# Will this change to a Trainium2 kernel pass its check?

The kernel runs 3 model parts in a row (beit, qwen317, starcoder3) on the 8 cores of one Trainium2 chip. It is written with Tile and Bass and kept as a source tree under src/, which a build step joins into one file. The check builds it, runs it in the instruction-level simulator with the race detector on, and compares the outputs with a reference. The source before the change passes.

## The change

~~~diff
--- a/src/qwen317/gate_up.py
+++ b/src/qwen317/gate_up.py
@@ -9,10 +9,9 @@
 def emit(k, j, half, g, w):
     groups.begin(k, g)
     k.pe.wait_ge(k.s["uf"], w + 1)
-    before = (lambda kt: [stream.need(k, load) for load in W_GU[kt // 4 * 6 : kt // 4 * 6 + 6]]) if j == 0 and half == 0 else None
-    ps, c = groups.pair(k, g), slice(half * HALF, half * HALF + HALF)
-    weights = (k["q_wg"], k["q_wu"])
-    groups.tokens(k, [ps[:, 0:HALF], ps[:, 512 : 512 + HALF]], lambda kt: k[f"qc{j}"][:, kt, :], lambda kt, n: weights[n][:, kt, c], KT, True, before)
+    before = (lambda kt: [stream.need(k, W_GU[half * 8 + kt // 4 * 2 + n]) for n in range(2)]) if j == 0 else None
+    ps, weights = groups.pair(k, g), (k[f"q_wg{half}"], k[f"q_wu{half}"])
+    groups.tokens(k, [ps[:, 0:HALF], ps[:, 512 : 512 + HALF]], lambda kt: k[f"qc{j}"][:, kt, :], lambda kt, n: weights[n][:, kt, :], KT, True, before)
     sem, value = groups.free(g)
     after(k.act.activation(out=k["qsil"][:, half, :], in_=ps[:, 0:HALF], func=ACTF.Silu), k.s["mm"], g + 1).then_inc(k.s[sem], 1)
     i = k.dve.tensor_tensor(out=k["qhid"][:, half, :], in0=ps[:, 512 : 512 + HALF], in1=k["qsil"][:, half, :], op=ALU.mult)
--- a/src/qwen317/plan.py
+++ b/src/qwen317/plan.py
@@ -14,7 +14,7 @@
 def place(k):
     arena.place(k, ATTEND, arena.WC, arena.WD)
     arena.place(k, [("q_wqkv", (128, KT, 512), BF), ("q_wo", (128, HEADS, 2048), BF)], arena.WB, arena.WC)
-    arena.place(k, [("q_wg", (128, KT, HID), BF), ("q_wu", (128, KT, HID), BF)], arena.WD, arena.OWN)
+    arena.place(k, [(f"q_w{n}{half}", (128, KT, HALF), BF) for half in range(2) for n in "gu"], arena.WD, arena.OWN)
     arena.place(k, [("q_wdn", (128, KH, 2048), BF)], arena.WB, arena.WC)
     at = arena.place(k, FFN, arena.LIVE + 8 * arena.KIB, arena.END)
     arena.place(k, [("qsil", (128, 2, HALF), BF)], at, arena.END)
@@ -28,10 +28,13 @@
         out += stream.blocks(k["q_wqkv"][:, :, at : at + w], weight(k, name), KT, step, w)
     return out + stream.blocks(k["q_wo"], weight(k, "o"), HEADS, HEADS, D, 512)
 def loads_ffn(k, guards):
-    gate, up = (stream.blocks(k[dst], weight(k, name), KT, 4, HID) for dst, name in (("q_wg", "gate"), ("q_wu", "up")))
-    both = [x for n in range(0, len(gate), 3) for x in gate[n : n + 3] + up[n : n + 3]]
+    both = []
+    for half in range(2):
+        c = slice(half * HALF, half * HALF + HALF)
+        gate, up = (stream.blocks(k[f"q_w{n}{half}"], weight(k, name)[:, :, c], KT, 4, HALF, HALF) for n, name in (("g", "gate"), ("u", "up")))
+        both += [x for pair in zip(gate, up) for x in pair]
     return stream.guarded(both + stream.blocks(k["q_wdn"], weight(k, "down"), KH, KH, D), guards)
 def weight(k, name):
     return k.ins["qwen317_w_" + name].rearrange("(k p) n -> p k n", p=128)
-W_QKV, W_O, W_GU, W_DN, W_END = range(12, 20), range(20, 24), range(24, 48), range(48, 56), 56
+W_QKV, W_O, W_GU, W_DN, W_END = range(12, 20), range(20, 24), range(24, 40), range(40, 48), 48
 
--- a/src/schedule.py
+++ b/src/schedule.py
@@ -28,10 +28,10 @@
     k.pool.sem_inc(k.s["d." + name], 1)
 def body(k):
     first = setup.first_loads(k)
-    first = stream.issue(k, first, beit.loads(k)[4:] + qwen.loads(k), 4)
+    first = stream.issue(k, first, beit.loads(k)[4:] + qwen.loads(k), 6)
     setup.later_loads(k)
-    first = stream.issue(k, first, qwen.loads_ffn(k, {0: [("a.op", 5), ("x.q1", 16)], 24: [("mm", 17), ("x.qf1", 16)]}), 3)
-    stream.issue(k, first, star.loads(k, {0: [("mm", 22)], 18: [("mm", 26), ("x.s3g1", 16)]}), 3)
+    first = stream.issue(k, first, qwen.loads_ffn(k, {0: [("a.op", 5), ("x.q1", 16)], 16: [("mm", 17), ("x.qf1", 16)]}), 4)
+    stream.issue(k, first, star.loads(k, {0: [("mm", 23)], 26: [("mm", 26)]}), 5)
     consts.emit(k)
     beit_qkv(k)
     tables.emit(k)
@@ -175,15 +175,15 @@
     gate_up.emit(k, 0, 0, 18, 6)
     up.emit(k, 4, 19, 7)
     gate_up.rows(k, 1)
-    gate_up.emit(k, 0, 1, 20, 6)
+    gate_up.emit(k, 1, 0, 20, 8)
     up.turn_hidden(k, 4, 19, 18)
     gate_up.turn_hidden(k, 0, 0, 18, 19)
     down.emit(k, 4, 21, 18, 13)
-    gate_up.emit(k, 1, 0, 22, 8)
-    gate_up.turn_hidden(k, 0, 1, 20, 20)
-    q_down.emit(k, 0, 0, 23, 20, 14)
-    q_down.emit(k, 0, 1, 24, 20, 15)
-    gate_up.turn_hidden(k, 1, 0, 22, 21)
+    gate_up.emit(k, 0, 1, 22, 6)
+    gate_up.turn_hidden(k, 1, 0, 20, 20)
+    gate_up.turn_hidden(k, 0, 1, 22, 21)
+    q_down.emit(k, 0, 0, 23, 21, 14)
+    q_down.emit(k, 0, 1, 24, 21, 15)
     for n in (2, 3):
         out.total(k, n, n + 6, False)
         out.collect(k, n, n + 6)
--- a/src/setup.py
+++ b/src/setup.py
@@ -22,6 +22,9 @@
 def first_loads(k):
     vectors.load_columns(k, k.act)
     vectors.load_rows(k, k.act, QKV_ROWS, "c.row")
+    vectors.load_head_gains(k, k.act)
+    tables.load(k, k.act)
+    vectors.load_gains(k, k.act, "beit", "c.vec")
     ln_in.load(k, k.sp, range(TILES))
     weights = beit.loads(k)
     first = stream.issue(k, 0, weights[0:3], 6)
@@ -30,13 +33,10 @@
         src = bass.AP(tensor=row, offset=head * 1279, ap=[[1, 128], [1, 1152]])
         k.sp.dma_start(out=k["pb"][:, head, :], in_=src).then_inc(k.s["c.pb"], 16)
     first = stream.issue(k, first, weights[3:4], 6)
-    vectors.load_gains(k, k.sp, "beit", "c.vec")
-    vectors.load_head_gains(k, k.sp)
-    tables.load(k, k.sp)
     ln_in.load_owned(k, k.sp)
-    vectors.load_rows(k, k.sp, [n for n, _ in vectors.ROWS if n not in QKV_ROWS], "c.row2")
     return first
 def later_loads(k):
+    vectors.load_rows(k, k.sp, [n for n, _ in vectors.ROWS if n not in QKV_ROWS], "c.row2")
     for layer in ("qwen317", "starcoder3"):
         vectors.load_gains(k, k.sp, layer, "c.vec2")
 QKV_ROWS = ("beit_b_q", "beit_b_k", "beit_b_v")
--- a/src/starcoder3/down.py
+++ b/src/starcoder3/down.py
@@ -9,7 +9,7 @@
     k.pe.wait_ge(k.s["tb"], v + 1)
     ps = groups.pair(k, g)
     groups.tokens(k, [ps[:, 0:512], ps[:, 512:1024]], lambda kt: k["qhidT"][:, j, kt, :],
-                  lambda kt, n: k["s_wdn"][:, kt, h * 1024 + n * 512 : h * 1024 + n * 512 + 512], KH)
+                  lambda kt, n: k[f"s_wdn{h}"][:, kt, n * 512 : n * 512 + 512], KH)
     sem, value = groups.free(g)
     parts.pack(k, ps, ("mm", g + 1), sem, q)
     parts.send(k, (sem, value + 2), q, k[f"ss{j}"][:, :, h * 128 : h * 128 + 128], f"x.s3s{j}h{h}")
--- a/src/starcoder3/plan.py
+++ b/src/starcoder3/plan.py
@@ -5,7 +5,7 @@
 def place(k):
     arena.place(k, [("s_wup0", (128, SPLIT, HID), BF)], arena.WA, arena.WB)
     arena.place(k, [("s_wup1", (128, KT - SPLIT, HID), BF)], arena.WC, arena.WD)
-    arena.place(k, [("s_wdn", (128, 6, 3072), BF)], arena.WD, arena.OWN)
+    arena.place(k, [(f"s_wdn{h}", (128, KH, 1024), BF) for h in range(3)], arena.WD, arena.OWN)
     arena.place(k, [(f"sr{j}", (128, 8, 384), BF) for j in range(CHUNKS)], arena.AGX, arena.RSX)
     arena.place(k, [(f"ss{j}", (128, 8, 384), BF) for j in range(CHUNKS)], arena.RSX + 4 * arena.KIB, arena.PART)
     arena.place(k, [(f"sc{j}", (128, KT, 128), BF) for j in range(CHUNKS)], arena.LIVE, arena.LIVE + 12 * arena.KIB)
@@ -14,8 +14,9 @@
 def loads(k, guards):
     up, down = (k.ins["starcoder3_w_" + name].rearrange("(k p) n -> p k n", p=128) for name in ("up", "down"))
     head, tail = stream.blocks(k["s_wup0"], up[:, 0:SPLIT], SPLIT, 4, HID), stream.blocks(k["s_wup1"], up[:, SPLIT:KT], KT - SPLIT, 4, HID)
-    return stream.guarded(head + tail + stream.blocks(k["s_wdn"], down, KH, KH, D), guards)
+    thirds = [x for h in range(3) for x in stream.blocks(k[f"s_wdn{h}"], down[:, :, h * 1024 : h * 1024 + 1024], KH, KH, 1024)]
+    return stream.guarded(head + tail + thirds, guards)
 def up_rows(k, kt, c):
     return k["s_wup0"][:, kt, c] if kt < SPLIT else k["s_wup1"][:, kt - SPLIT, c]
-W_UP, W_DN = range(56, 74), range(74, 86)
+W_UP, W_DN = range(48, 66), range(66, 78)
 
~~~

## Review

The diff splits q_wg and q_wu into halves, swaps two gate_up calls in src/schedule.py and renumbers load guards. This look reads src/qwen317/plan.py around its hunks: where do the FFN tiles lie, and which loads does each index range name?

~~~text
$ cat -n src/qwen317/plan.py | sed -n '1,42p'
1	from src.common import arena, stream
2	from src.common.core import BF, F32
3	from src.qwen317.config import CHUNKS, D, HALF, HEADS, HID, KH, KT
4	TABLES = [("cos", (128, CHUNKS, 64), BF), ("sin", (128, CHUNKS, 64), BF), ("rot1", (128, CHUNKS, 384), BF), ("rot2", (128, CHUNKS, 384), BF)]
5	OWNED = [("qx2", (128, CHUNKS, 256), F32), ("y1", (128, CHUNKS, 256), BF)]
6	ATTEND = [
7	    ("qraw", (128, CHUNKS, 512), BF), ("qa", (128, CHUNKS, 384), BF), ("qb", (128, CHUNKS, 384), BF), ("qrow", (128, CHUNKS, 384), BF), ("qkT", (128, CHUNKS, 3, 128), BF),
8	    ("qpt", (128, 512), BF), ("qmixT", (128, 2, 256), BF),
9	    ("qsq", (128, 3, 128), BF), ("qsum", (128, CHUNKS, 2), F32), ("qrc", (128, CHUNKS, 2), F32), ("qss", (128, CHUNKS, 4), F32), ("qrs", (128, CHUNKS, 4), F32), ("qsc", (128, CHUNKS, 2), F32), ("qnm", (128, CHUNKS, 2), F32), ("qbi", (128, CHUNKS, 2), F32),
10	]
11	FFN = [("qc0", (128, KT, 128), BF), ("qc1", (128, KT, 128), BF), ("qhid", (128, 2, HALF), BF), ("qhidT", (128, 2, KH, 128), BF)]
12	SEMS = ("n.cs", "n.rot", "n.act", "n.dv", "n.pl", "n.ex", "n.pn")
13	FAR = ("x.q0", "x.q1", "x.qs0", "x.qs1", "x.qf0", "x.qf1", "x.y1")
14	def place(k):
15	    arena.place(k, ATTEND, arena.WC, arena.WD)
16	    arena.place(k, [("q_wqkv", (128, KT, 512), BF), ("q_wo", (128, HEADS, 2048), BF)], arena.WB, arena.WC)
17	    arena.place(k, [("q_wg", (128, KT, HID), BF), ("q_wu", (128, KT, HID), BF)], arena.WD, arena.OWN)
18	    arena.place(k, [("q_wdn", (128, KH, 2048), BF)], arena.WB, arena.WC)
19	    at = arena.place(k, FFN, arena.LIVE + 8 * arena.KIB, arena.END)
20	    arena.place(k, [("qsil", (128, 2, HALF), BF)], at, arena.END)
21	    arena.place(k, [("qp", (128, CHUNKS, HEADS, 256), BF)], arena.RSX + 14 * arena.KIB, arena.PART)
22	    arena.place(k, [(f"qr{j}", (128, 8, 256), BF) for j in range(CHUNKS)], arena.AGX + 10 * arena.KIB, arena.RSX)
23	    for j, at in ((0, 0), (1, 10)):
24	        arena.place(k, [(f"qs{j}", (128, 8, 256), BF)], arena.RSX + at * arena.KIB, arena.PART)
25	def loads(k):
26	    out = []
27	    for name, w, at, step in (("q", 256, 0, 4), ("k", 128, 256, 8), ("v", 128, 384, 8)):
28	        out += stream.blocks(k["q_wqkv"][:, :, at : at + w], weight(k, name), KT, step, w)
29	    return out + stream.blocks(k["q_wo"], weight(k, "o"), HEADS, HEADS, D, 512)
30	def loads_ffn(k, guards):
31	    gate, up = (stream.blocks(k[dst], weight(k, name), KT, 4, HID) for dst, name in (("q_wg", "gate"), ("q_wu", "up")))
32	    both = [x for n in range(0, len(gate), 3) for x in gate[n : n + 3] + up[n : n + 3]]
33	    return stream.guarded(both + stream.blocks(k["q_wdn"], weight(k, "down"), KH, KH, D), guards)
34	def weight(k, name):
35	    return k.ins["qwen317_w_" + name].rearrange("(k p) n -> p k n", p=128)
36	W_QKV, W_O, W_GU, W_DN, W_END = range(12, 20), range(20, 24), range(24, 48), range(48, 56), 56
~~~

FFN holds qhid as (128, 2, HALF) at line 11, qsil likewise at line 20, and lines 30-36 give the load order and ranges. The middle index of qhid in the diff is half, not j. This look, from the diff's hunk, asks what src/qwen317/gate_up.py waits on before it writes qhid and which reader turn_hidden is.

~~~text
$ cat -n src/qwen317/gate_up.py | sed -n '1,50p'
1	from src.common import groups, stream, turn, unfold
2	from src.common.core import ACTF, ALU
3	from src.common.order import after
4	from src.qwen317.config import HALF, KT
5	from src.qwen317.plan import W_GU
6	def rows(k, j):
7	    k.dve.wait_ge(k.s["mm"], QKV_GROUP[j] + 1)
8	    unfold.emit(k, k[f"qc{j}"][:], k[f"qr{j}"][:], KT, f"x.qf{j}", 16)
9	def emit(k, j, half, g, w):
10	    groups.begin(k, g)
11	    k.pe.wait_ge(k.s["uf"], w + 1)
12	    before = (lambda kt: [stream.need(k, load) for load in W_GU[kt // 4 * 6 : kt // 4 * 6 + 6]]) if j == 0 and half == 0 else None
13	    ps, c = groups.pair(k, g), slice(half * HALF, half * HALF + HALF)
14	    weights = (k["q_wg"], k["q_wu"])
15	    groups.tokens(k, [ps[:, 0:HALF], ps[:, 512 : 512 + HALF]], lambda kt: k[f"qc{j}"][:, kt, :], lambda kt, n: weights[n][:, kt, c], KT, True, before)
16	    sem, value = groups.free(g)
17	    after(k.act.activation(out=k["qsil"][:, half, :], in_=ps[:, 0:HALF], func=ACTF.Silu), k.s["mm"], g + 1).then_inc(k.s[sem], 1)
18	    i = k.dve.tensor_tensor(out=k["qhid"][:, half, :], in0=ps[:, 512 : 512 + HALF], in1=k["qsil"][:, half, :], op=ALU.mult)
19	    after(i, k.s[sem], value + 1).then_inc(k.s[sem], 1)
20	def turn_hidden(k, j, half, g, v):
21	    sem, value = groups.free(g)
22	    k.pe.wait_ge(k.s[sem], value + 2)
23	    turn.emit(k, v, k["qhidT"][:, j, half * 3 : half * 3 + 3, :].rearrange("p b t -> p (b t)"), k["qhid"][:, half, :], 3)
24	QKV_GROUP = (6, 8)
~~~

Line 18 writes qhid[:, half] on dve behind act alone, and line 23 turns it after a pe wait on groups.free; moving (1, 0) before turn_hidden(0, 0) may overwrite unread values. Other hazards: W_GU waits, moved loads, star guards, s_wdn thirds. This look takes the name groups.free from there: which semaphores do groups set and wait on?

~~~text
$ grep -rnE '^def |wait_ge|then_inc|return|after\(|range\(|transpose|tensor_copy' src/common/groups.py
3:def pair(k, g):
4:    return k.ps[g % 3]
5:def free(g):
6:    return RING[g % 3], 2 * (USED + g // 3)
7:def begin(k, g):
9:    k.pe.wait_ge(k.s[sem], value)
10:def tokens(k, outs, lhs, rhs, kt, first=True, before=None, steps=None):
11:    for i in steps or range(kt):
17:        last.then_inc(k.s["mm"], 1)
18:def add_row(k, out, row):
~~~

The earlier gate_up lines named turn.emit as the function that transposes qhid. This look reads src/common/turn.py whole: on which engine is the turned block copied out, and which earlier turn must be drained before a new one begins?

~~~text
$ cat -n src/common/turn.py | sed -n '1,40p'
1	from src.common import arena
2	from src.common.order import after
3	def transposes(k, v, src, blocks):
4	    k.pe.wait_ge(k.s["tb"], v)
5	    out = arena.turn_bank(k, blocks * 128)
6	    for b in range(blocks):
7	        i = k.pe.transpose(out[:, b * 128 : b * 128 + 128], src[:, b * 128 : b * 128 + 128], k["ident"][:])
8	    i.then_inc(k.s["tp"], 1)
9	def copy_out(k, v, dst, blocks, act=False):
10	    out = arena.turn_bank(k, blocks * 128)
11	    i = k.act.copy(out=dst, in_=out) if act else k.dve.tensor_copy(out=dst, in_=out)
12	    after(i, k.s["tp"], v + 1).then_inc(k.s["tb"], 1)
13	def emit(k, v, dst, src, blocks):
14	    transposes(k, v, src, blocks)
15	    copy_out(k, v, dst, blocks)
~~~

Turn v waits tb at v (line 4), and copy_out drains on dve, or act if asked (line 11); groups rotate three pairs. So the drain of turn 18 decides whether the qhid overwrite is ordered with turn 19. This look follows the diff's hunk in src/schedule.py: what stands around those calls?

~~~text
$ cat -n src/schedule.py | sed -n '145,220p'
145	    q_qkv.turn_rows(k, 0, 14)
146	    q_qkv.matmul(k, 1, 8, 5)
147	    q_scores.matmul(k, 0, 9, 14)
148	    q_qkv.rotate(k, 1, 8)
149	    q_scores.exp(k, 0, 9)
150	    q_mix.divide(k, 0, 9)
151	    q_qkv.scale(k, 1)
152	    q_mix.emit(k, 0, 15, 10)
153	    q_qkv.turn_rows(k, 1, 16)
154	    q_oproj.emit(k, 0, 0, 10, 11, 8)
155	    q_scores.matmul(k, 1, 12, 16)
156	    q_scores.exp(k, 1, 12)
157	    q_oproj.emit(k, 0, 1, 10, 13, 9)
158	    mid.total(k, 3, 5)
159	    q_mix.divide(k, 1, 12)
160	    q_mix.emit(k, 1, 17, 14)
161	    mid.mean(k, 3, 5)
162	    q_oproj.emit(k, 1, 0, 14, 15, 10)
163	    q_oproj.emit(k, 1, 1, 14, 16, 11)
164	    mid.gather(k, 3, 5, 2)
165	    down.emit(k, 3, 17, 13, 12)
166	    q_mid.total(k, 0, 6)
167	    q_mid.mean(k, 0, 6)
168	    q_mid.gather(k, 0, 6, 3)
169	    consts.table(k, ACTF.Silu)
170	    q_mid.total(k, 1, 7)
171	    q_mid.mean(k, 1, 7)
172	    q_mid.gather(k, 1, 7, 3)
173	    gate_up.rows(k, 0)
174	def qwen_ffn(k):
175	    gate_up.emit(k, 0, 0, 18, 6)
176	    up.emit(k, 4, 19, 7)
177	    gate_up.rows(k, 1)
178	    gate_up.emit(k, 0, 1, 20, 6)
179	    up.turn_hidden(k, 4, 19, 18)
180	    gate_up.turn_hidden(k, 0, 0, 18, 19)
181	    down.emit(k, 4, 21, 18, 13)
182	    gate_up.emit(k, 1, 0, 22, 8)
183	    gate_up.turn_hidden(k, 0, 1, 20, 20)
184	    q_down.emit(k, 0, 0, 23, 20, 14)
185	    q_down.emit(k, 0, 1, 24, 20, 15)
186	    gate_up.turn_hidden(k, 1, 0, 22, 21)
187	    for n in (2, 3):
188	        out.total(k, n, n + 6, False)
189	        out.collect(k, n, n + 6)
190	    gate_up.emit(k, 1, 1, 25, 8)
191	    q_out.total(k, 0, 10)
192	    s_in.stats(k, 0, 10)
193	    gate_up.turn_hidden(k, 1, 1, 25, 22)
194	    s_in.mean(k, 0, 10)
195	    q_down.emit(k, 1, 0, 26, 22, 16, range(0, 3))
196	    collected(k, "y0", "x.y0", 5)
197	    s_in.gather(k, 0, 10, 4)
198	    q_down.emit(k, 1, 0, 26, 22, 16, range(3, 6))
199	    q_down.emit(k, 1, 1, 27, 22, 17)
200	    q_out.collect(k, 0, 10)
201	def star_layer(k):
202	    q_out.total(k, 1, 11)
203	    s_in.stats(k, 1, 11)
204	    s_up.rows(k, 0)
205	    s_up.emit(k, 0, 28, 9, range(0, 8))
206	    s_in.mean(k, 1, 11)
207	    s_up.emit(k, 0, 28, 9, range(8, 16))
208	    s_in.gather(k, 1, 11, 4)
209	    q_out.collect(k, 1, 11)
210	    s_up.emit(k, 0, 28, 9, range(16, 24))
211	    s_up.rows(k, 1)
212	    s_up.emit(k, 1, 29, 10)
213	    s_up.turn_hidden(k, 0, 0, 28, 23)
214	    s_up.turn_hidden(k, 0, 1, 28, 24)
215	    for h in range(3):
216	        s_down.emit(k, 0, h, 30 + h, 24, 18 + h)
217	    s_up.turn_hidden(k, 1, 0, 29, 25)
218	    s_up.turn_hidden(k, 1, 1, 29, 26)
219	    collected(k, "y1", "x.y1", 4)
220	    s_down.emit(k, 1, 0, 33, 26, 21)
~~~

The earlier lines of src/common/turn.py left open which engine drains turn 18, issued by up.turn_hidden in the diff. This look greps the turn calls and the tb and uf semaphores over src: which engine does that function use, and which lines raise tb and uf?

~~~text
$ grep -rnE 'def turn_hidden|turn\.(emit|copy_out|transposes)|s\["(tb|uf)"\]|import .*\bup\b' src
src/starcoder3/down.py:9:    k.pe.wait_ge(k.s["tb"], v + 1)
src/starcoder3/up.py:15:        k.pe.wait_ge(k.s["uf"], w + 1)
src/starcoder3/up.py:23:def turn_hidden(k, j, half, g, v):
src/starcoder3/up.py:26:    turn.emit(k, v, k["qhidT"][:, j, half * 3 : half * 3 + 3, :].rearrange("p b t -> p (b t)"), k["shid"][:, j, half, :], 3)
src/qwen317/down.py:10:        k.pe.wait_ge(k.s["tb"], v + 1)
src/qwen317/mix.py:15:    pe.wait_ge(k.s["tb"], v)
src/qwen317/mix.py:22:    turn.copy_out(k, v, k["qpt"][:, 0 : n * 256], 2 * n)
src/qwen317/mix.py:24:    pe.wait_ge(k.s["tb"], v + 1)
src/qwen317/scores.py:8:    pe.wait_ge(k.s["tb"], v + 1)
src/qwen317/qkv.py:13:    k.pe.wait_ge(k.s["uf"], w + 1)
src/qwen317/qkv.py:43:    turn.emit(k, v, k["qkT"][:, j].rearrange("p h t -> p (h t)"), k["qrow"][:, j, :], 3)
src/qwen317/gate_up.py:11:    k.pe.wait_ge(k.s["uf"], w + 1)
src/qwen317/gate_up.py:20:def turn_hidden(k, j, half, g, v):
src/qwen317/gate_up.py:23:    turn.emit(k, v, k["qhidT"][:, j, half * 3 : half * 3 + 3, :].rearrange("p b t -> p (b t)"), k["qhid"][:, half, :], 3)
src/schedule.py:2:from src.beit import down, ln_in, mid, mix, oproj, out, plan as beit, qkv, scores, up
src/schedule.py:7:from src.starcoder3 import down as s_down, ln_in as s_in, out as s_out, plan as star, up as s_up
src/common/turn.py:4:    k.pe.wait_ge(k.s["tb"], v)
src/common/turn.py:12:    after(i, k.s["tp"], v + 1).then_inc(k.s["tb"], 1)
src/common/unfold.py:6:    after(i, k.s[recv], count).then_inc(k.s["uf"], 1)
src/beit/down.py:9:    k.pe.wait_ge(k.s["tb"], v + 1)
src/beit/mix.py:8:    turn.transposes(k, 2 * n + head, k["p"][:, n % 2, head, :], TILES)
src/beit/mix.py:9:    turn.copy_out(k, 2 * n + head, k["pt"][:, head, :], TILES, act=head == 1)
src/beit/mix.py:14:        pe.wait_ge(k.s["tb"], 2 * n + head + 1)
src/beit/up.py:17:    k.pe.wait_ge(k.s["uf"], w + 1)
src/beit/up.py:30:def turn_hidden(k, n, g, v):
src/beit/up.py:33:    turn.emit(k, v, k["hidT"][:, n % 2].rearrange("p b t -> p (b t)"), k["hid"][:, n % 2, :], KH)
~~~

The diff renumbers loads and changes the depth passed to stream.issue, so the rule behind need, issue, blocks and guarded must be known. This look takes the name stream from the diff: what does src/common/stream.py wait on and raise for each load?

~~~text
$ grep -rnE . src/common/stream.py
1:RING = 6
2:def alloc(k):
3:    for r in range(RING):
4:        k.s[f"w{r}"] = k.tc.alloc_semaphore(f"w{r}")
5:def issue(k, first, loads, depth):
6:    for n, (dst, src, guard) in enumerate(loads):
7:        load = first + n
8:        sem = k.s[f"w{load % RING}"]
9:        if load >= depth:
10:            k.sp.wait_ge(k.s[f"w{(load - depth) % RING}"], 16 * ((load - depth) // RING + 1))
11:        for name, value in guard or ():
12:            k.sp.wait_ge(k.s[name], value)
13:        k.sp.dma_start(out=dst, in_=src).then_inc(sem, 16)
14:    return first + len(loads)
15:def blocks(dst, src, kt, step, width, cut=256):
16:    return [(dst[:, a : a + step, c : min(c + cut, width)], src[:, a : a + step, c : min(c + cut, width)], None) for a in range(0, kt, step) for c in range(0, width, cut)]
17:def guarded(loads, guards):
18:    return [(dst, src, guards.get(n)) for n, (dst, src, _) in enumerate(loads)]
19:def need(k, load):
20:    k.pe.wait_ge(k.s[f"w{load % RING}"], 16 * (load // RING + 1))
~~~

Line 33 of src/beit/up.py drains turn 18 through turn.emit without act, so on dve, and src/common/stream.py raises a ring of six, awaited in order. The moved constant loads stay open. This look takes c.vec, c.row2 and tables.load from the diff's src/setup.py hunk: who raises and who awaits those semaphores, and to which totals?

~~~text
$ grep -rnE '"(c\.(vec|vec2|row|row2|hg|pb)|n\.cs|n\.rot|x\.s3g1)"|load_(gains|head_gains|rows|columns|owned)|tables\.load|def load|c\.[a-z0-9]+"' src
src/starcoder3/plan.py:4:FAR = ("x.s3g0", "x.s3g1", "x.s3s0h0", "x.s3s0h1", "x.s3s0h2", "x.s3s1h0", "x.s3s1h1", "x.s3s1h2", "x.y2c0", "x.y2c1")
src/starcoder3/plan.py:14:def loads(k, guards):
src/qwen317/tables.py:3:def load(k, queue):
src/qwen317/tables.py:5:        queue.dma_start(out=k[name][:], in_=k.ins["qwen317_" + name].rearrange("(c p) d -> p c d", p=128)).then_inc(k.s["n.cs"], 16)
src/qwen317/tables.py:7:    g, rot = k.pool, k.s["n.rot"]
src/qwen317/tables.py:8:    g.wait_ge(k.s["n.cs"], 32)
src/qwen317/tables.py:9:    g.wait_ge(k.s["c.gqk"], 32)
src/qwen317/plan.py:12:SEMS = ("n.cs", "n.rot", "n.act", "n.dv", "n.pl", "n.ex", "n.pn")
src/qwen317/plan.py:25:def loads(k):
src/qwen317/plan.py:30:def loads_ffn(k, guards):
src/qwen317/ln_in.py:7:        k.dve.wait_ge(k.s["c.vec2"], 16 * LATER)
src/qwen317/qkv.py:25:        v.wait_ge(k.s["n.rot"], 18)
src/schedule.py:34:    stream.issue(k, first, star.loads(k, {0: [("mm", 22)], 18: [("mm", 26), ("x.s3g1", 16)]}), 3)
src/schedule.py:49:    k.pe.wait_ge(k.s["c.dve"], 1)
src/common/consts.py:4:SEMS = ("c.dve", "c.pool")
src/common/consts.py:11:    v, g, dv, pl = k.dve, k.pool, k.s["c.dve"], k.s["c.pool"]
src/common/consts.py:21:    v, dv = k.dve, k.s["c.dve"]
src/common/consts.py:23:    after(v.tensor_reduce(out=k["same"][:], in_=ident, axis=AX.X, op=ALU.add), k.s["c.pool"], 1).then_inc(dv, 1)
src/common/vectors.py:12:SEMS = ("c.ga", "c.vec", "c.vec2", "c.row", "c.row2", "c.gqk")
src/common/vectors.py:23:def load_columns(k, queue):
src/common/vectors.py:25:        queue.dma_start(out=k["gab"][:, n * 8 : n * 8 + 8], in_=k.ins[name].rearrange("(p k) -> p k", k=8)).then_inc(k.s["c.ga"], 16)
src/common/vectors.py:26:def load_gains(k, queue, layer, sem):
src/common/vectors.py:34:def load_head_gains(k, queue):
src/common/vectors.py:37:        queue.dma_start(out=k["gqk"][:, n * 128 : n * 128 + 128], in_=wide).then_inc(k.s["c.gqk"], 16)
src/common/vectors.py:38:def load_rows(k, queue, names, sem):
src/common/vectors.py:43:    after(k.dve.tensor_copy(out=k["gT"][:], in_=k["gab"][:, 0:8]), k.s["c.ga"], 32)
src/beit/plan.py:15:SEMS = ("c.x0", "c.x1", "c.x2", "c.x3", "c.x4", "c.xo", "c.pb", "l.dv", "l.pl", "l.act", "l.pe", "l.ev", "l.fold", "q.pe", "a.sc", "a.mx", "a.av", "a.dv", "a.t1", "a.me", "a.op", "o.pl")
src/beit/plan.py:23:def loads(k):
src/beit/ln_in.py:7:def load(k, queue, tiles):
src/beit/ln_in.py:10:def load_owned(k, queue):
src/beit/ln_in.py:14:        queue.dma_start(out=k["xo"][c * 16 : c * 16 + 16, :, :], in_=x[c, bass.ds(pid * 16, 16), :, :]).then_inc(k.s["c.xo"], 16)
src/beit/ln_in.py:49:    pe.wait_ge(k.s["c.ga"], 32)
src/beit/ln_in.py:52:    pe.wait_ge(k.s["c.row"], 48)
src/beit/mid.py:9:    g.wait_ge(k.s["c.vec"], 16 * BEIT)
src/beit/mid.py:12:    g.wait_ge(k.s["c.xo"], 128)
src/beit/up.py:15:        k.pe.wait_ge(k.s["c.row2"], 32)
src/beit/scores.py:12:        pe.wait_ge(k.s["c.pb"], 32)
src/beit/scores.py:13:        pe.wait_ge(k.s["c.pool"], 2)
src/beit/scores.py:14:        pe.wait_ge(k.s["c.dve"], FILLED)
src/setup.py:23:    vectors.load_columns(k, k.act)
(52 lines in all)
~~~

Waits that were printed name whole totals: n.cs 32, c.gqk 32, c.row 48, c.row2 32, c.xo 128; x.s3g1 stays unresolved. src/beit/up.py:15 awaits c.row2, now queued behind beit.loads on sp. This look reads src/beit/plan.py, printed with def loads at line 23: are those loads guarded by counts, and where do beit tiles lie?

~~~text
$ cat -n src/beit/plan.py | sed -n '1,50p'
1	from src.beit.config import HEADS, HID, KH, KT, T, TILES, UNITS
2	from src.common import arena, stream
3	from src.common.core import BF, F32
4	WEIGHTS = [("b_wqkv", (128, 3, KT, 128), BF), ("b_wo", (128, 1024), BF), ("b_wup", (128, KT, HID), BF), ("b_wdn", (128, KH, 1024), BF)]
5	OWNED = [("xo", (128, TILES, 128), BF), ("xb", (128, TILES, 128), F32), ("y0", (128, TILES, 128), BF), ("bl", (128, 128), F32), ("bm", (128, 128), F32)]
6	FIRST = [
7	    ("x", (128, TILES, 1024), BF), ("xn", (128, 2, 1024), BF), ("hc", (128, TILES, KT, 128), BF), ("st12", (128, 2, 12), F32), ("mv2", (128, TILES, 2), F32),
8	    ("ve1", (128, TILES), F32), ("rs1", (128, TILES), F32), ("nm1", (128, TILES), F32), ("bcol", (128, 3), F32), ("bqs", (128, 1), F32),
9	]
10	ATTEND = [
11	    ("v", (128, TILES, 128), BF), ("qz", (128, HEADS, TILES, 128), BF), ("kT", (128, TILES, 128), BF), ("pb", (128, HEADS, 1152), BF), ("pt", (128, HEADS, T), BF),
12	    ("psum", (128, 2, HEADS), F32), ("rcp", (128, 2, HEADS), F32), ("mixn", (128, 2, 128), BF), ("mixT", (128, 2, 128), BF), ("nmax", (128, 2, HEADS), F32), ("p", (128, 2, HEADS, T), BF),
13	]
14	FFN = [("fc", (128, 2, KT, 128), BF), ("hid", (128, 2, HID), BF), ("hidT", (128, 2, KH, 128), BF)]
15	SEMS = ("c.x0", "c.x1", "c.x2", "c.x3", "c.x4", "c.xo", "c.pb", "l.dv", "l.pl", "l.act", "l.pe", "l.ev", "l.fold", "q.pe", "a.sc", "a.mx", "a.av", "a.dv", "a.t1", "a.me", "a.op", "o.pl")
16	FAR = tuple(f"x.s{n}" for n in range(4)) + tuple(f"x.g{n}" for n in range(4)) + ("x.y0",)
17	def place(k):
18	    arena.place(k, WEIGHTS, arena.WA, arena.WB)
19	    for name, at, limit in (("fr", arena.AGX, arena.RSX), ("bs", arena.RSX, arena.PART)):
20	        arena.place(k, [(f"{name}{n}", (128, 8, tiles * 128), BF) for n, (_, tiles) in enumerate(UNITS)], at, limit)
21	    arena.place(k, FIRST + ATTEND, arena.WD, arena.OWN)
22	    arena.place(k, FFN, arena.LIVE, arena.END)
23	def loads(k):
24	    i, out = k.ins, []
25	    for n, name in enumerate(("q", "k", "v")):
26	        out.append((k["b_wqkv"][:, n], i["beit_w_" + name].rearrange("(p k) n -> p k n", k=KT), None))
27	    out.append((k["b_wo"][:], i["beit_w_o"][:, :], None))
28	    up, down = i["beit_w_up"].rearrange("(k p) n -> p k n", p=128), i["beit_w_down"].rearrange("(k p) n -> p k n", p=128)
29	    return out + stream.blocks(k["b_wup"], up, KT, 4, HID) + stream.blocks(k["b_wdn"], down, KH, KH, 1024)
30	W_QKV, W_O, W_UP, W_DN, W_END = range(0, 3), 3, range(4, 8), range(8, 12), 12
~~~

Those loads carry no guards (lines 23-29), so c.row2 follows only depth waits; beit tiles FIRST and ATTEND share WD to OWN. The silu of group 20 overwrites qsil[:, 0], ordered only if uf is raised behind group 18's multiply. This look opens src/common/unfold.py, named by rows in src/qwen317/gate_up.py: which engine raises uf?

~~~text
$ cat -n src/common/unfold.py | sed -n '1,20p'
1	from src.common.core import CORES
2	from src.common.order import after
3	def emit(k, dst, every, blocks, recv, count):
4	    src = every.rearrange("p r (k t) -> p k r t", k=blocks)
5	    i = k.dve.tensor_copy(out=dst.rearrange("p k (r t) -> p k r t", r=CORES), in_=src)
6	    after(i, k.s[recv], count).then_inc(k.s["uf"], 1)
~~~

Lines 5-6 of unfold.py show dve copies the rows and then raises uf. Still open is whether the s_wdn thirds, freed at mm 23 and mm 26, overlay halves still being read, since their place lists differ. This look takes HALF, KT and KH from both plan files: which sizes do the configs give?

~~~text
$ grep -rnE '\b(HALF|KT|KH|HID|D|SPLIT|HEADS|CHUNKS)\b.*= |^(WA|WB|WC|WD|OWN|KIB|LIVE|AGX|ROWS|USED|RING|def place).*' src
src/starcoder3/config.py:1:D, HID = 3072, 768
src/starcoder3/config.py:2:CHUNKS = 2
src/starcoder3/config.py:3:KT, KH = 24, 6
src/starcoder3/config.py:6:HALF = 384
src/starcoder3/config.py:7:SPLIT = 16
src/starcoder3/plan.py:5:def place(k):
src/qwen317/config.py:1:D, DH, HEADS, HID = 2048, 128, 2, 768
src/qwen317/config.py:2:CHUNKS = 2
src/qwen317/config.py:3:KT, KH = 16, 6
src/qwen317/config.py:6:HALF = 384
src/qwen317/plan.py:5:OWNED = [("qx2", (128, CHUNKS, 256), F32), ("y1", (128, CHUNKS, 256), BF)]
src/qwen317/plan.py:14:def place(k):
src/common/arena.py:3:KIB = 1024
src/common/arena.py:5:WA = CONST + 17 * KIB
src/common/arena.py:6:WB = WA + 24 * KIB
src/common/arena.py:7:WC = WB + 24 * KIB
src/common/arena.py:8:WD = WC + 12 * KIB
src/common/arena.py:9:OWN = WD + 48 * KIB
src/common/arena.py:10:AGX = OWN + 15 * KIB
src/common/arena.py:13:LIVE = PART + 10 * KIB
src/common/arena.py:20:def place(k, table, at, limit):
src/common/groups.py:2:USED = 7
src/common/stream.py:1:RING = 6
src/common/order.py:2:RING = ("r0", "r1", "r2")
src/common/vectors.py:10:ROWS = [("beit_b_q", 128), ("beit_b_k", 128), ("beit_b_v", 128), ("beit_b_up", 512), ("starcoder3_b_up", 768)]
src/beit/config.py:1:T, D, HEADS, DH, HID = 640, 1024, 2, 64, 512
src/beit/config.py:3:KT, KH = 8, 4
src/beit/plan.py:5:OWNED = [("xo", (128, TILES, 128), BF), ("xb", (128, TILES, 128), F32), ("y0", (128, TILES, 128), BF), ("bl", (128, 128), F32), ("bm", (128, 128), F32)]
src/beit/plan.py:17:def place(k):
src/setup.py:8:def place(k):
~~~

KT 16, KH 6 and HALF 384 make each q_w half and each s_wdn third 12 KiB, and the four halves match the 48 KiB from WD to OWN. Still open are the readers that wait by load number. This look takes need, W_GU and W_DN from stream.py and the plans: which waits cover the q_wdn blocks and the s_wdn thirds?

~~~text
$ grep -rnE 'need\(|W_DN|W_UP|W_GU|"?qhid"|"?qsil"|s_wdn|q_wdn|W_END' src
src/starcoder3/down.py:3:from src.starcoder3.plan import W_DN
src/starcoder3/down.py:6:        for load in W_DN[4 * h : 4 * h + 4]:
src/starcoder3/down.py:7:            stream.need(k, load)
src/starcoder3/down.py:12:                  lambda kt, n: k["s_wdn"][:, kt, h * 1024 + n * 512 : h * 1024 + n * 512 + 512], KH)
src/starcoder3/plan.py:8:    arena.place(k, [("s_wdn", (128, 6, 3072), BF)], arena.WD, arena.OWN)
src/starcoder3/plan.py:17:    return stream.guarded(head + tail + stream.blocks(k["s_wdn"], down, KH, KH, D), guards)
src/starcoder3/plan.py:20:W_UP, W_DN = range(56, 74), range(74, 86)
src/starcoder3/up.py:5:from src.starcoder3.plan import W_UP, up_rows
src/starcoder3/up.py:16:    before = (lambda kt: [stream.need(k, load) for load in W_UP[kt // 4 * 3 : kt // 4 * 3 + 3]]) if j == 0 else None
src/qwen317/down.py:3:from src.qwen317.plan import W_DN
src/qwen317/down.py:6:        for load in W_DN[4 * h : 4 * h + 4]:
src/qwen317/down.py:7:            stream.need(k, load)
src/qwen317/down.py:13:                  lambda kt, n: k["q_wdn"][:, kt, h * 1024 + n * 512 : h * 1024 + n * 512 + 512], KH, steps=steps)
src/qwen317/plan.py:11:FFN = [("qc0", (128, KT, 128), BF), ("qc1", (128, KT, 128), BF), ("qhid", (128, 2, HALF), BF), ("qhidT", (128, 2, KH, 128), BF)]
src/qwen317/plan.py:18:    arena.place(k, [("q_wdn", (128, KH, 2048), BF)], arena.WB, arena.WC)
src/qwen317/plan.py:20:    arena.place(k, [("qsil", (128, 2, HALF), BF)], at, arena.END)
src/qwen317/plan.py:33:    return stream.guarded(both + stream.blocks(k["q_wdn"], weight(k, "down"), KH, KH, D), guards)
src/qwen317/plan.py:36:W_QKV, W_O, W_GU, W_DN, W_END = range(12, 20), range(20, 24), range(24, 48), range(48, 56), 56
src/qwen317/qkv.py:12:            stream.need(k, load)
src/qwen317/gate_up.py:5:from src.qwen317.plan import W_GU
src/qwen317/gate_up.py:12:    before = (lambda kt: [stream.need(k, load) for load in W_GU[kt // 4 * 6 : kt // 4 * 6 + 6]]) if j == 0 and half == 0 else None
src/qwen317/gate_up.py:17:    after(k.act.activation(out=k["qsil"][:, half, :], in_=ps[:, 0:HALF], func=ACTF.Silu), k.s["mm"], g + 1).then_inc(k.s[sem], 1)
src/qwen317/gate_up.py:18:    i = k.dve.tensor_tensor(out=k["qhid"][:, half, :], in0=ps[:, 512 : 512 + HALF], in1=k["qsil"][:, half, :], op=ALU.mult)
src/qwen317/gate_up.py:23:    turn.emit(k, v, k["qhidT"][:, j, half * 3 : half * 3 + 3, :].rearrange("p b t -> p (b t)"), k["qhid"][:, half, :], 3)
src/qwen317/oproj.py:7:            stream.need(k, load)
src/common/stream.py:19:def need(k, load):
src/beit/down.py:2:from src.beit.plan import W_DN
src/beit/down.py:6:        for load in W_DN:
src/beit/down.py:7:            stream.need(k, load)
src/beit/plan.py:30:W_QKV, W_O, W_UP, W_DN, W_END = range(0, 3), 3, range(4, 8), range(8, 12), 12
src/beit/ln_in.py:51:        stream.need(k, load)
src/beit/up.py:2:from src.beit.plan import W_UP
src/beit/up.py:21:    before = (lambda kt: [stream.need(k, W_UP[kt // 4 * 2 + c]) for c in range(2)]) if n == 0 else None
src/beit/oproj.py:7:        stream.need(k, W_O)
~~~

Line 6 of src/qwen317/down.py and line 6 of src/starcoder3/down.py each take four block loads of W_DN per h, and qhid shows one writer line and one reader line, gate_up.py:18 and 23. The looks did not open arena.place, and the purpose of the dropped x.s3g1 guard stays unresolved. Does overwriting qhid[:, 0] show as wrong values?

## Verdict

1. The change splits the gate and up weights by half, renumbers loads, and moves gate_up (1, 0) ahead of turn_hidden(0, 0).
2. qhid and qsil are indexed by half, not j (plan.py:11, 20; gate_up.py:17-18). Before, pe ran turn_hidden(0, 0) (schedule.py:180) ahead of group 22 (line 182), so dve's multiply for (1, 0), behind mm 23, followed that read.
3. Now dve writes (1, 0) into qhid[:, 0] and only then drains turn 18 (beit/up.py:33, turn.py:11). Turn 19 waits for tb 19 (turn.py:4), so pe reads after the overwrite. The order is fixed, hence no race: qhidT for j 0, half 0 receives chunk 1's values, and q_down for j 0 uses them.
4. qsil[:, 0]: group 20 waits for uf 9, which dve raises in unfold.py:5-6 behind group 18's multiply. This hazard is closed.
5. Weights: each half and third is 12 KiB. With consecutive placement (likely; arena.place unread), thirds 0 and 1 overlay half 0, read by groups 18 and 20 before mm 23; third 2 overlays q_wg1 and waits for mm 26, after group 25. The dropped x.s3g1 is open, of low weight.
6. Loads: 16 gate/up, 8 q_wdn and 12 star down blocks match the ranges; stream.py:9-10 orders the ring. Moved constants await whole totals where printed. The tb chain already stood behind rows(1), so a deadlock is unlikely.
7. Step 3 weighs most: wrong values.

Forecast: wrong values.

## The check

~~~text
tile_stack_beit_qwen317_starcoder3.py: 44 modules, 1307 lines
Relative error of output 0 in the simulator: 3.385e-03
Relative error of output 1 in the simulator: 2.601e-01
Relative error of output 2 in the simulator: 2.589e-01
E   AssertionError: relative error 2.601245e-01 > 2e-2 in output 1
E   assert 0.2601244838662089 < 0.02
1 failed
~~~

## Finding the cause

Yes: output 1 misses at 2.601e-01 and output 2 at 2.589e-01, output 0 stays at 3.385e-03, and no race is named. This look reads the changed src/qwen317/gate_up.py, where the diff left qhid indexed by half: at which lines do the writer and the reader now stand?

~~~text
$ cat -n src/qwen317/gate_up.py | sed -n '1,24p'
1	from src.common import groups, stream, turn, unfold
2	from src.common.core import ACTF, ALU
3	from src.common.order import after
4	from src.qwen317.config import HALF, KT
5	from src.qwen317.plan import W_GU
6	def rows(k, j):
7	    k.dve.wait_ge(k.s["mm"], QKV_GROUP[j] + 1)
8	    unfold.emit(k, k[f"qc{j}"][:], k[f"qr{j}"][:], KT, f"x.qf{j}", 16)
9	def emit(k, j, half, g, w):
10	    groups.begin(k, g)
11	    k.pe.wait_ge(k.s["uf"], w + 1)
12	    before = (lambda kt: [stream.need(k, W_GU[half * 8 + kt // 4 * 2 + n]) for n in range(2)]) if j == 0 else None
13	    ps, weights = groups.pair(k, g), (k[f"q_wg{half}"], k[f"q_wu{half}"])
14	    groups.tokens(k, [ps[:, 0:HALF], ps[:, 512 : 512 + HALF]], lambda kt: k[f"qc{j}"][:, kt, :], lambda kt, n: weights[n][:, kt, :], KT, True, before)
15	    sem, value = groups.free(g)
16	    after(k.act.activation(out=k["qsil"][:, half, :], in_=ps[:, 0:HALF], func=ACTF.Silu), k.s["mm"], g + 1).then_inc(k.s[sem], 1)
17	    i = k.dve.tensor_tensor(out=k["qhid"][:, half, :], in0=ps[:, 512 : 512 + HALF], in1=k["qsil"][:, half, :], op=ALU.mult)
18	    after(i, k.s[sem], value + 1).then_inc(k.s[sem], 1)
19	def turn_hidden(k, j, half, g, v):
20	    sem, value = groups.free(g)
21	    k.pe.wait_ge(k.s[sem], value + 2)
22	    turn.emit(k, v, k["qhidT"][:, j, half * 3 : half * 3 + 3, :].rearrange("p b t -> p (b t)"), k["qhid"][:, half, :], 3)
23	QKV_GROUP = (6, 8)
~~~

The writer stands at line 17 and the reader at line 22, both indexed by half. A slot per chunk j would reuse slot 0 at group 22 and slot 1 at group 25. This look reads the changed order in src/schedule.py, from the diff: does each turn_hidden stand ahead of the next multiply for its chunk?

~~~text
$ cat -n src/schedule.py | sed -n '172,202p'
172	    q_mid.gather(k, 1, 7, 3)
173	    gate_up.rows(k, 0)
174	def qwen_ffn(k):
175	    gate_up.emit(k, 0, 0, 18, 6)
176	    up.emit(k, 4, 19, 7)
177	    gate_up.rows(k, 1)
178	    gate_up.emit(k, 1, 0, 20, 8)
179	    up.turn_hidden(k, 4, 19, 18)
180	    gate_up.turn_hidden(k, 0, 0, 18, 19)
181	    down.emit(k, 4, 21, 18, 13)
182	    gate_up.emit(k, 0, 1, 22, 6)
183	    gate_up.turn_hidden(k, 1, 0, 20, 20)
184	    gate_up.turn_hidden(k, 0, 1, 22, 21)
185	    q_down.emit(k, 0, 0, 23, 21, 14)
186	    q_down.emit(k, 0, 1, 24, 21, 15)
187	    for n in (2, 3):
188	        out.total(k, n, n + 6, False)
189	        out.collect(k, n, n + 6)
190	    gate_up.emit(k, 1, 1, 25, 8)
191	    q_out.total(k, 0, 10)
192	    s_in.stats(k, 0, 10)
193	    gate_up.turn_hidden(k, 1, 1, 25, 22)
194	    s_in.mean(k, 0, 10)
195	    q_down.emit(k, 1, 0, 26, 22, 16, range(0, 3))
196	    collected(k, "y0", "x.y0", 5)
197	    s_in.gather(k, 0, 10, 4)
198	    q_down.emit(k, 1, 0, 26, 22, 16, range(3, 6))
199	    q_down.emit(k, 1, 1, 27, 22, 17)
200	    q_out.collect(k, 0, 10)
201	def star_layer(k):
202	    q_out.total(k, 1, 11)
~~~

Yes: turn_hidden(0, 0) at line 180 precedes group 22 at 182, and turn_hidden(1, 0) at 183 precedes group 25 at 190. The patch indexes qhid by j at lines 17 and 22, same size and same order of calls. Does the check then accept outputs 1 and 2?

The check reports relative error 2.601e-01 in output 1; output 2 is also off, likely because it follows from output 1. gate_up.py:17 writes qhid[:, half, :] and line 22 reads it, so both chunks share slot 0 for half 0. The change moved gate_up.emit(k, 1, 0, 20, 8) to schedule.py:178, ahead of turn_hidden(0, 0) at line 180. On dve the multiply of group 20 precedes the drain of turn 18, which raises tb to 19; turn 19 on pe waits for that count, so it always transposes chunk 1's values into qhidT for j 0, half 0. q_down groups 23 and 24 then use them for chunk 0. The setting line is schedule.py:178.

~~~diff
--- a/src/qwen317/gate_up.py
+++ b/src/qwen317/gate_up.py
@@ -14,11 +14,11 @@
     groups.tokens(k, [ps[:, 0:HALF], ps[:, 512 : 512 + HALF]], lambda kt: k[f"qc{j}"][:, kt, :], lambda kt, n: weights[n][:, kt, :], KT, True, before)
     sem, value = groups.free(g)
     after(k.act.activation(out=k["qsil"][:, half, :], in_=ps[:, 0:HALF], func=ACTF.Silu), k.s["mm"], g + 1).then_inc(k.s[sem], 1)
-    i = k.dve.tensor_tensor(out=k["qhid"][:, half, :], in0=ps[:, 512 : 512 + HALF], in1=k["qsil"][:, half, :], op=ALU.mult)
+    i = k.dve.tensor_tensor(out=k["qhid"][:, j, :], in0=ps[:, 512 : 512 + HALF], in1=k["qsil"][:, half, :], op=ALU.mult)
     after(i, k.s[sem], value + 1).then_inc(k.s[sem], 1)
 def turn_hidden(k, j, half, g, v):
     sem, value = groups.free(g)
     k.pe.wait_ge(k.s[sem], value + 2)
-    turn.emit(k, v, k["qhidT"][:, j, half * 3 : half * 3 + 3, :].rearrange("p b t -> p (b t)"), k["qhid"][:, half, :], 3)
+    turn.emit(k, v, k["qhidT"][:, j, half * 3 : half * 3 + 3, :].rearrange("p b t -> p (b t)"), k["qhid"][:, j, :], 3)
 QKV_GROUP = (6, 8)
 
~~~

The check likely passes: groups 18 and 20 write separate slots, group 22 reuses slot 0 behind turn 19 on pe, and group 25 reuses slot 1 behind turn 20. Outputs 1 and 2 should fall below 2e-2, with no race named.

~~~text
tile_stack_beit_qwen317_starcoder3.py: 44 modules, 1307 lines
Relative error of output 0 in the simulator: 3.385e-03
Relative error of output 1 in the simulator: 4.868e-03
Relative error of output 2 in the simulator: 5.447e-03
1 passed
~~~

The fix was run again with one part left out at a time (lines of the changed kernel):
- src/qwen317/gate_up.py:17: needed; without it: E   concourse.bass_interp.WorkerRaceCondition: Worker process crashed during simulation: 1 (exit code 1), 2 (exit code 1), 3 (exit code 1), 4 (exit code 1), 5 (exit code 1), 6 (exit code 1), 7 (exit c
- src/qwen317/gate_up.py:22: needed; without it: E   concourse.bass_interp.WorkerRaceCondition: Worker process crashed during simulation: 1 (exit code 1), 2 (exit code 1), 3 (exit code 1), 4 (exit code 1), 5 (exit code 1), 6 (exit code 1), 7 (exit c

## Why

In the changed kernel, src/schedule.py:178 places gate_up.emit(k, 1, 0, 20, 8) ahead of gate_up.turn_hidden(k, 0, 0, 18, 19) at line 180, while src/qwen317/gate_up.py:17 and 22 index qhid by half, so for half 0 both chunks use qhid[:, 0]. On dve the multiply of group 20 precedes the copy of turn 18, which raises tb to 19; turn 19 on pe waits for that count and so transposes chunk 1's values for chunk 0. The check showed 2.601e-01 in output 1 and named no race. Indexing qhid by j on both lines passed, with 4.868e-03 in output 1; either line alone ended in a race. In the original and the passing source, each qhid slot's turn_hidden stood before the emit that rewrote the slot; in the failing one, slot 0's rewriting emit stood first.

Read before the verdict: src/qwen317/plan.py:1-42, src/qwen317/gate_up.py:1-50, src/common/turn.py:1-40, src/schedule.py:145-220, src/beit/plan.py:1-50, src/common/unfold.py:1-20.
